# Will this change to a Trainium2 kernel pass its check?

The kernel runs 3 model parts in a row (whispe, codegen350, persimmon) on the 8 cores of one Trainium2 chip. It is written with Tile and Bass and kept as a source tree under src/, which a build step joins into one file. The check builds it, runs it in the instruction-level simulator with the race detector on, and compares the outputs with a reference. The source before the change passes.

## The change

~~~diff
--- a/src/schedule.py
+++ b/src/schedule.py
@@ -97,14 +97,13 @@
     drain(merge, fold)
     c_setup.place(env, c)
     up, p_fold = w_mlp.up(env, w, 2), p_setup.fold(env, p, const)
-    play(up)
+    play((p_fold, 4), (up, 2))
     w_mlp.finish(env, w, 1, 6)
     norm = {b: c_norm.norm_in(env, c, pool, w.y0, b, (4, 7)[b]) for b in (1, 0)}
-    play((p_fold, 2), norm[1], p_fold)
+    play(norm[1], up, norm[1], up)
+    drain(norm[1])
     w_mlp.finish(env, w, 0, 5)
-    play(norm[1], p_fold, norm[0])
-    drain(norm[1])
-    play(norm[0], p_fold)
+    play(norm[0], (p_fold, 2), norm[0], (p_fold, 2))
     drain(norm[0], p_fold, up, w_mlp.down(env, w, 2, part(env, 0)))
 def codegen(env, const, pool, w, c, p):
     project = c_qkv.Project(env, c, pool)
~~~

## Review

The diff moves steps of p_fold, up and norm[1] around w_mlp.finish in src/schedule.py. This read starts from the hunk: which calls come before line 97?

~~~text
$ cat -n src/schedule.py | sed -n '1,80p'
1	from src.codegen350 import attention as c_attention
2	from src.codegen350 import mlp as c_mlp
3	from src.codegen350 import norm_in as c_norm
4	from src.codegen350 import qkv as c_qkv
5	from src.codegen350 import setup as c_setup
6	from src.common.env import ACT, BF16, P, RANKS
7	from src.common.exchange import Exchange
8	from src.common.order import chain, drain, play, weave
9	from src.common.stream import Stream
10	from src.common.vectors import BiasRows
11	from src.persimmon import finish as p_finish
12	from src.persimmon import mlp as p_mlp
13	from src.persimmon import norm_in as p_norm
14	from src.persimmon import setup as p_setup
15	from src.whispe import attention as w_attention
16	from src.whispe import merge as w_merge
17	from src.whispe import mlp as w_mlp
18	from src.whispe import norm_in as w_norm
19	from src.whispe import qkv as w_qkv
20	from src.whispe import setup as w_setup
21	def run(env, stack, const, pool):
22	    env.stream, env.bias = Stream(env), BiasRows(env, const, 1024)
23	    w, c, p = w_setup.load(env, const), c_setup.load_small(env, const), p_setup.load_small(env, const)
24	    c_setup.load(env, c)
25	    env.exchange = Exchange(env, stack, 28)
26	    w_setup.place(env, w)
27	    with env.tc.manual_schedule():
28	        env.consts.warm(env, 26)
29	        att = whispe_front(env, const, pool, w)
30	        w_setup.place_hidden(env, w)
31	        whispe_attention(env, const, pool, w, c, p, att)
32	        whispe_mlp(env, const, pool, w, c, p)
33	        codegen(env, const, pool, w, c, p)
34	        persimmon(env, w, c, p)
35	def part(env, n):
36	    return env.arena.place(f"part{n % 2}", [P, RANKS, 256], BF16)
37	def whispe_front(env, const, pool, w):
38	    norm, project, warm = w_norm.NormIn(env, w, pool), w_qkv.Project(env, w), env.consts.warm
39	    w_setup.turn_gains(env, w, const)
40	    norm.moments(0)
41	    norm.normalize(0)
42	    norm.moments(1)
43	    norm.normalize(1)
44	    for tt in (2, 3, 4):
45	        norm.moments(tt)
46	    norm.turn(0, 2)
47	    warm(env, 2)
48	    norm.affine(0)
49	    w_setup.turn(env, w, const)
50	    norm.normalize(2)
51	    norm.normalize(3)
52	    norm.moments(5)
53	    project.turned("k", 0)
54	    project.turned("q", 0)
55	    project.values(0)
56	    norm.turn(1, 2)
57	    norm.affine(1)
58	    norm.normalize(4)
59	    norm.normalize(5)
60	    project.turned("k", 1)
61	    project.turned("q", 1)
62	    project.values(1)
63	    norm.turn(2, 2)
64	    warm(env, 3)
65	    norm.affine(2)
66	    project.turned("k", 2)
67	    att = w_attention.attention(env, w, pool, (2, 3, 0, 1, 4, 5))
68	    play(att)
69	    project.values(2)
70	    project.turned("q", 2)
71	    return att
72	def whispe_attention(env, const, pool, w, c, p, att):
73	    fold = w_setup.fold(env, w, const)
74	    play((att, 2), fold)
75	    for _ in range(8):
76	        play(att, fold)
77	    c_setup.widen(env, c)
78	    merge = w_merge.merge(env, w, pool, 0)
79	    play(merge, (att, 2))
80	    env.consts.warm(env, 8, 5)
~~~

Lines 1 to 80 show the front phases, with part placed in env.arena; the bodies of play and drain are in src/common/order.py and were not shown. This read asks for the rest of src/schedule.py: what surrounds the hunk and what follows the final drain?

~~~text
$ cat -n src/schedule.py | sed -n '81,150p'
81	    drain(merge, att, fold)
82	    c_setup.turn(env, c, const)
83	    p_setup.turn(env, p, const)
84	    env.consts.table(env, ACT.Gelu_apprx_tanh)
85	    env.consts.warm(env, 3, 5)
86	def whispe_mlp(env, const, pool, w, c, p):
87	    p_setup.load(env, p, "w_up", env.consts.probe(env, env.exchange.inbox.h[1][:, 0, 0, :]))
88	    w_mlp.up_hot(env, w, 1)
89	    fold = c_setup.fold(env, c, const)
90	    for _ in w_mlp.up(env, w, 0):
91	        play((fold, 3))
92	    merge = w_merge.merge(env, w, pool, 1)
93	    play(merge)
94	    for b in (1, 0):
95	        for _ in w_mlp.down(env, w, b, part(env, 1 - b)):
96	            play((fold, 2), merge)
97	    drain(merge, fold)
98	    c_setup.place(env, c)
99	    up, p_fold = w_mlp.up(env, w, 2), p_setup.fold(env, p, const)
100	    play(up)
101	    w_mlp.finish(env, w, 1, 6)
102	    norm = {b: c_norm.norm_in(env, c, pool, w.y0, b, (4, 7)[b]) for b in (1, 0)}
103	    play((p_fold, 2), norm[1], p_fold)
104	    w_mlp.finish(env, w, 0, 5)
105	    play(norm[1], p_fold, norm[0])
106	    drain(norm[1])
107	    play(norm[0], p_fold)
108	    drain(norm[0], p_fold, up, w_mlp.down(env, w, 2, part(env, 0)))
109	def codegen(env, const, pool, w, c, p):
110	    project = c_qkv.Project(env, c, pool)
111	    drain(project.run(1))
112	    c_mlp.up_hot(env, c, 1)
113	    env.consts.table(env, ACT.Exp)
114	    keys = project.run(0, False)
115	    play(keys)
116	    p_setup.load(env, p, "w_down", project.last)
117	    drain(keys, p_setup.scale(env, p))
118	    down = [c_mlp.Down(env, c, b, part(env, b)) for b in (0, 1)]
119	    weave(c_attention.attention(env, c, pool, 1), down[1].mlp())
120	    drain(down[1].attention())
121	    add = p_setup.add(env, p)
122	    queries = project.queries(0)
123	    play(queries, (add, 2))
124	    drain(queries)
125	    att = c_attention.attention(env, c, pool, 0)
126	    play((att, 2), add, att)
127	    c_mlp.finish(env, c, w.y0, 1, 7)
128	    p_setup.place(env, p)
129	    y1 = c.y1[:, :, 32:64]
130	    norm = p_norm.norm_in(env, p, pool, y1, 6)
131	    play(norm)
132	    play(att)
133	    up = c_mlp.up(env, c, 0)
134	    play(norm, att)
135	    drain(norm)
136	    p_finish.send_residual(env, p, y1)
137	    drain(att, add, up, down[0].mlp())
138	    w_mlp.finish(env, w, 2, 3)
139	    drain(down[0].attention())
140	    w_mlp.rows_out(env, w, 1)
141	def persimmon(env, w, c, p):
142	    p_mlp.up(env, p)
143	    p_finish.take_residual(env, p)
144	    for half in range(2):
145	        p_mlp.down(env, p, 0, half)
146	    c_mlp.finish(env, c, w.y0, 0, 6)
147	    c_mlp.rows_out(env, c, 7)
148	    finish = [p_finish.Finish(env, p, tt, 2 + tt) for tt in range(2)]
149	    p_mlp.down(env, p, 1, 0)
150	    for half in range(2):
~~~

The hunk of the diff uses play, drain, w_mlp.up, w_mlp.finish, p_setup.fold and c_norm.norm_in. This listing of src/common/order.py asks how many generator steps each play argument advances.

~~~text
$ grep -rnE . src/common/order.py
1:def play(*line):
2:    for item in line:
3:        stage, n = item if isinstance(item, tuple) else (item, 1)
4:        for _ in range(n):
5:            if hasattr(stage, "__next__"):
6:                next(stage, None)
7:            else:
8:                stage()
9:def drain(*stages):
10:    for stage in stages:
11:        for _ in stage:
12:            pass
13:def chain(*stages):
14:    for stage in stages:
15:        if hasattr(stage, "__next__"):
16:            yield from stage
17:        else:
18:            made = stage()
19:            if hasattr(made, "__next__"):
20:                yield from made
21:            else:
22:                yield
23:def weave(main, *others, every=1, first=0):
24:    rest = chain(*others)
25:    for n, _ in enumerate(main):
26:        if n >= first and (n - first) % every == every - 1:
27:            next(rest, None)
28:    drain(rest)
~~~

An argument (stage, n) advances a generator n steps and a bare one advances one step, so the changed first play runs four p_fold steps and two up steps where one up step stood alone. This read follows p_setup from the diff: which tiles and banks do the p_fold steps use?

~~~text
$ cat -n src/persimmon/setup.py | sed -n '1,75p'
1	from src.common.env import ALU, BF16, F32, P
2	from src.common.fold import add_high, fold_bias, scale_high
3	from src.common.vectors import load_rows, turn_rows
4	from src.persimmon import config as C
5	class State:
6	    pass
7	def load_small(env, const):
8	    st = State()
9	    w = lambda n: env.ins["persimmon_" + n]
10	    sec = env.stream.section("persimmon_small")
11	    st.rows, st.spans = load_rows(const, sec, {k: w(k) for k in ("g_m", "b_m", "b_up")}, "p", None)
12	    env.bias.add_load(sec, "p.b_down", w("b_down"), None)
13	    sec.issue()
14	    return st
15	def load(env, st, name, behind=None):
16	    sec = env.stream.section(f"persimmon_{name}")
17	    setattr(st, name, sec.weight(f"p.{name}", env.ins["persimmon_" + name], 8))
18	    sec.issue(behind=behind)
19	def turn(env, st, const):
20	    st.cols = turn_rows(env, const, env.arena.bank(3, [P, 128], BF16, "cols"), st.rows, st.spans, "p")
21	def fold(env, st, const):
22	    ps = env.arena.bank(1, [P, C.HT], F32, "fold")
23	    yield from fold_bias(env, ps, st.w_up, st.cols.exact("b_m"))
24	    st.b_up = const.tile([P, C.HT], F32, name="p_b_up")
25	    env.nc.vector.tensor_tensor(st.b_up[:], ps[:], st.cols.col("b_up"), op=ALU.add)
26	def scale(env, st):
27	    return scale_high(env, st.w_up, st.cols.col("g_m"))
28	def add(env, st):
29	    return add_high(env, st.w_up, st.cols.col("g_m"))
30	def place(env, st):
31	    a = env.arena
32	    st.hid = a.place("p.hid", [P, C.HT, C.TOKENS], BF16)
33	    st.xn_own = a.place("p.xn_own", [P, C.KH, C.BLOCK], BF16)
34	    st.twice = a.place("p.twice", [P, 2, C.KH, C.BLOCK], BF16)
35	    st.x_flat = a.place("p.x_flat", [P, 2, C.TOKENS], BF16)
36	    st.y2 = a.place("p.y2", [P, C.TT, C.COLS], BF16)
~~~

The order.py listing showed that step counts are literal. This read follows w_mlp from the diff: which banks do the steps of up, finish and down write?

~~~text
$ cat -n src/whispe/mlp.py | sed -n '1,80p'
1	from src.common.arena import Banks
2	from src.common.env import ACT, ALU, BF16, F32, P, RANKS
3	from src.common.hot import Hot, hidden_jobs
4	from src.common.mlp import Partial, hidden, total
5	from src.whispe import config as C
6	def up(env, st, b, banks=(0, 1)):
7	    def gelu(t, ps):
8	        env.nc.scalar.activation(st.hid[b][:, t, :], ps, ACT.Gelu_apprx_tanh, bias=st.b_up[:, t : t + 1])
9	    return hidden(env, Banks(env.arena, banks, "w_up"), st.w_up, lambda kt: env.exchange.inbox.h[b][:, :, kt, :], C.HT, gelu)
10	def up_hot(env, st, b):
11	    def gelu(t, engine, ps):
12	        return engine.activation(st.hid[b][:, t, :], ps, ACT.Gelu_apprx_tanh, bias=st.b_up[:, t : t + 1])
13	    src = env.exchange.inbox.h[b]
14	    jobs = hidden_jobs(st.w_up, lambda kt: src[:, :, kt, :], C.HT, gelu)
15	    Hot(env, f"w_up{b}", (0, 1), (env.nc.scalar,)).run(jobs, [st.w_up, src], [st.hid[b], st.b_up])
16	def down(env, st, b, part, banks=(2, 3, 4, 5)):
17	    terms = [(st.w_down[:, ht, :], st.hid[b][:, ht, :]) for ht in range(C.HT)]
18	    yield from Partial(env, Banks(env.arena, banks, "w_dn"), part, C.KT, ("dve", "act")).add(terms, True, True)
19	    env.exchange.scatter(env.exchange.inbox.parts[b][:], part[:].rearrange("p s f -> p (s f)"))
20	def finish(env, st, b, bank):
21	    own = slice(b * C.BLOCK, (b + 1) * C.BLOCK)
22	    ps = env.arena.bank(bank, [P, C.KT, C.BLOCK], F32, "w_sum")
23	    total(env, ps[:], env.exchange.inbox.parts[b][:].rearrange("p r (k i) -> p r k i", i=C.BLOCK), env.consts.ident)
24	    for ct in range(C.KT):
25	        env.bias.onto_features("w.b_down", ps[:, ct, :], ct, True)
26	    env.nc.vector.tensor_tensor(st.y0[:, :, own], ps[:], st.x1[:, :, own], op=ALU.add)
27	def rows_out(env, st, bank):
28	    nc, y0 = env.nc, env.exchange.inbox.y0
29	    ps = env.arena.bank(bank, [C.OWN, C.DIM], BF16, "w_rows")
30	    for kt in range(C.KT):
31	        nc.tensor.transpose(ps[:, kt * P : (kt + 1) * P], st.y0[:, kt, :], env.consts.ident[:])
32	    rows = env.arena.place("w.rows", [C.OWN, C.DIM], BF16)
33	    nc.scalar.copy(rows[:], ps[:])
34	    by_core = y0[:, :].rearrange("(b r i) n -> r b i n", r=RANKS, i=C.BLOCK)
35	    env.exchange.to_zero(y0[:, :], lambda r: by_core[r], rows[:], lambda: nc.sync.dma_start(env.outs[0][:, :], y0[:, :]))
~~~

The persimmon fold goes through fold_bias (persimmon/setup.py:23), imported from src/common/fold.py. What does one step of it issue, and where does it yield?

~~~text
$ grep -rnE . src/common/fold.py
1:from src.common.env import ALU, P
2:def fold_bias(env, ps, w, bias):
3:    k_tiles = w.shape[1]
4:    for t in range(w.shape[2] // P):
5:        for kt in range(k_tiles):
6:            env.nc.tensor.matmul(ps[:, t : t + 1], w[:, kt, t * P : (t + 1) * P], bias[:, kt : kt + 1], start=kt == 0, stop=kt == k_tiles - 1)
7:        yield
8:def fold_gain(env, w, gain, engine="dve"):
9:    for kt in range(w.shape[1]):
10:        if engine == "pool":
11:            env.nc.gpsimd.tensor_scalar(w[:, kt, :], w[:, kt, :], gain[:, kt : kt + 1], 1.0, op0=ALU.mult, op1=ALU.mult)
12:        else:
13:            env.nc.vector.tensor_scalar(w[:, kt, :], w[:, kt, :], gain[:, kt : kt + 1], None, op0=ALU.mult)
14:        yield
15:def scale_high(env, w, gain):
16:    half = w.shape[1] // 2
17:    for kt in range(half, 2 * half):
18:        env.nc.gpsimd.tensor_scalar(w[:, kt, :], w[:, kt, :], gain[:, kt : kt + 1], 1.0, op0=ALU.mult, op1=ALU.mult)
19:        yield
20:def add_high(env, w, gain):
21:    half = w.shape[1] // 2
22:    for kt in range(half):
23:        env.nc.vector.scalar_tensor_tensor(w[:, kt, :], w[:, kt, :], gain[:, kt : kt + 1], w[:, kt + half, :], op0=ALU.mult, op1=ALU.add)
24:        yield
~~~

p_fold allocates bank 1 at its first step (setup.py:22) and its final read of that bank, at line 25, comes only after all matmul steps; w_mlp.up defaults to banks 0 and 1 (mlp.py:6). Hazard A: up taking bank 1 while fold is open. Hazard B: norm banks 4 and 7 against finish 6 and 5. Hazard C: order of tiles placed in the arena. What does Banks, imported from src/common/arena.py, rotate?

~~~text
$ cat -n src/common/arena.py | sed -n '1,80p'
1	from concourse import mybir
2	BANK, FLOAT32 = 2048, mybir.dt.float32
3	BLOCKS = range(3)
4	def _row(base, *items):
5	    out = {}
6	    for name, size in items:
7	        out[name] = (base, size)
8	        base += size
9	    return out
10	def _end(row):
11	    return max(a + n for a, n in row.values())
12	_W1 = _row(0, ("w.w_k", 2048), ("w.w_q", 2048), ("w.w_v", 2048), ("w.w_o", 16384), ("w.w_up", 8192), ("w.w_down", 8192))
13	_W2 = _row(_end(_W1), ("c.w_kqv", 6144), ("c.w_o", 2048), ("c.w_up", 8192), ("c.w_down", 8192))
14	_W3 = _row(_end(_W2), ("p.w_up", 32768), ("p.w_down", 32768))
15	_HID = _row(0, *[(f"w.hid{b}", 2048) for b in BLOCKS])
16	_P_ACT = _row(_W1["w.w_o"][0], ("p.hid", 4096), ("p.xn_own", 512), ("p.twice", 1024))
17	_IN = _row(_end(_W3), ("in.mix0", 1024), ("in.mix1", 512), *[(f"in.h{b}", 4096) for b in BLOCKS], *[(f"in.parts{b}", 4096) for b in BLOCKS], ("in.cols", 1024))
18	_FRONT = _row(_end(_IN), *[(f"w.x{t}", 2048) for t in range(6)], ("w.q0", 1536), ("w.q1", 1536), ("w.k", 1536), ("w.v", 1536), ("w.h", 12288))
19	_SOFT = _row(_end(_IN), *[(f"w.p{i}", 1536) for i in BLOCKS], *[(f"w.pt{i}", 1536) for i in BLOCKS])
20	_C_ACT = _row(_end(_IN), ("c.h_own", 1024), ("c.q0", 1024), ("c.q1", 1024), ("c.k", 1024), ("c.v", 1024), ("c.mix", 1024), ("c.hid", 4096),
21	              *[(f"c.p{i}", 1024) for i in range(2)], *[(f"c.pt{i}", 1024) for i in range(2)], ("c.y1", 1024))
22	_TABLES = _row(_FRONT["w.h"][0], ("c.wide", 2048))
23	_PART = _row(_FRONT["w.h"][0], ("part0", 4096), ("part1", 4096), ("w.rows", 2048), ("c.rows", 2048))
24	_P_PART = _row(_PART["part0"][0], ("part00", 2048), ("part01", 2048), ("part10", 2048), ("part11", 2048))
25	_BACK = _row(_end(_FRONT), ("w.mix0", 1024), ("w.mix1", 512), ("w.x1", 3072), *[(f"w.h2_own{b}", 512) for b in BLOCKS], ("w.y0", 1536), ("w.own", 2048))
26	_P_BACK = _row(_end(_FRONT), ("p.x_flat", 1024), ("p.y2", 1024), ("p.pos0", 1024), ("p.pos1", 1024))
27	PLAN = {**_W1, **_W2, **_W3, **_HID, **_P_ACT, **_IN, **_FRONT, **_SOFT, **_C_ACT, **_TABLES, **_PART, **_P_PART, **_BACK, **_P_BACK}
28	class Arena:
29	    def __init__(self, env, stack):
30	        self.sbuf = stack.enter_context(env.tc.tile_pool(name="arena", bufs=1))
31	        self.psum = stack.enter_context(env.tc.psum_pool(name="banks", bufs=1))
32	    def place(self, name, shape, dtype):
33	        at, size = PLAN[name]
34	        n = {"bfloat16": 2, "float32": 4}[dtype.name]
35	        for d in shape[1:]:
36	            n *= d
37	        assert n <= size, (name, n, size)
38	        return self.sbuf.tile(list(shape), dtype, name=name.replace(".", "_"), offset=at)
39	    def bank(self, first, shape, dtype, name):
40	        return self.psum.tile(list(shape), dtype, name=name, tag=f"bank{first}_{name}", offset=first * BANK)
41	class Banks:
42	    def __init__(self, arena, firsts, name):
43	        self.arena, self.firsts, self.name, self.n = arena, firsts, name, 0
44	    def next(self):
45	        return self.firsts[self.n % len(self.firsts)]
46	    def take(self, shape, dtype):
47	        first = self.next()
48	        self.n += 1
49	        return self.arena.bank(first, shape, dtype, self.name)
50	class Ring:
51	    def __init__(self, arena, names):
52	        self.arena, self.names, self.n = arena, names, 0
53	    def take(self, shape, dtype):
54	        self.n += 1
55	        return self.arena.place(self.names[(self.n - 1) % len(self.names)], shape, dtype)
~~~

w_mlp.up returns hidden from src/common/mlp.py (mlp.py:4 and 9). At how many points does hidden yield, and when does each step take the next bank?

~~~text
$ cat -n src/common/mlp.py | sed -n '1,80p'
1	from src.common.env import F32, P
2	SPAN, BLOCK = 256, 32
3	def hidden(env, banks, w, src, tiles, evacuate):
4	    nc = env.nc
5	    k_tiles = w.shape[1]
6	    for t in range(tiles):
7	        ps = banks.take([P, SPAN], F32)
8	        for kt in range(k_tiles):
9	            nc.tensor.matmul(ps[:], w[:, kt, t * P : (t + 1) * P], src(kt), start=kt == 0, stop=kt == k_tiles - 1)
10	        evacuate(t, ps[:])
11	        yield
12	class Partial:
13	    def __init__(self, env, banks, part, tiles, engines):
14	        self.env, self.part, self.tiles, self.engines = env, part, tiles, engines
15	        self.banks, self.open = banks, {}
16	    def add(self, terms, first, last):
17	        nc = self.env.nc
18	        for pair in range(self.tiles // 2):
19	            ps = self.open.get(pair) or self.banks.take([P, 2, SPAN], F32)
20	            self.open[pair] = ps
21	            for j in range(2):
22	                out = slice((2 * pair + j) * P, (2 * pair + j + 1) * P)
23	                for n, (w, src) in enumerate(terms):
24	                    start = first and n == 0 and j == 0
25	                    nc.tensor.matmul(ps[:, j, :], w[:, out], src, start=start, stop=last and n == len(terms) - 1, skip_group_check=True)
26	            if last:
27	                self._evacuate(pair, ps)
28	            yield
29	    def _evacuate(self, pair, ps):
30	        nc = self.env.nc
31	        dst = self.part[:, :, 2 * pair * BLOCK : (2 * pair + 2) * BLOCK].rearrange("p s (j i) -> p j s i", j=2)
32	        src = ps[:].rearrange("p j (s i) -> p j s i", i=BLOCK)
33	        if self.engines[pair % len(self.engines)] == "act":
34	            nc.scalar.copy(dst, src)
35	        else:
36	            nc.vector.tensor_copy(dst, src)
37	def total(env, ps, parts, ident, more=(), start=True):
38	    terms = [parts[:, r, :] for r in range(8)] + list(more)
39	    for n, term in enumerate(terms):
40	        env.nc.tensor.matmul(ps, ident[:], term, start=start and n == 0, stop=False, skip_group_check=True)
~~~

persimmon fold yields once per 128 columns of w_up (fold.py:4-7), and up yields by C.HT of whispe. What are the HT values and related constants in the config files, which decide whether four steps end the fold?

~~~text
$ grep -rnE '\b(HT|HIDDEN|KT|KH|TT|BLOCK|TOKENS|DIM)\b.*=' src
src/common/mlp.py:2:SPAN, BLOCK = 256, 32
src/common/mlp.py:31:        dst = self.part[:, :, 2 * pair * BLOCK : (2 * pair + 2) * BLOCK].rearrange("p s (j i) -> p j s i", j=2)
src/whispe/config.py:2:TOKENS, DIM, HEADS, HEAD_DIM, HIDDEN = 768, 1024, 16, 64, 4096
src/whispe/config.py:5:BLOCK, BLOCKS = 32, 3
src/whispe/config.py:9:KT = DIM // 128
src/whispe/config.py:10:HT = HIDDEN // 8 // 128
src/whispe/config.py:11:TT = TOKENS // 128
src/whispe/norm_in.py:10:        self.mv = pool.tile([P, C.TT, 2], F32, name="mv", bufs=1)
src/whispe/norm_in.py:11:        self.rstd = pool.tile([P, C.TT], F32, name="rstd", bufs=1)
src/whispe/norm_in.py:12:        self.shift = pool.tile([P, C.TT], F32, name="shift", bufs=1)
src/whispe/setup.py:17:    st.g_a, st.b_a = (const.tile([P, C.KT], BF16, name=f"w_{n}") for n in ("g_a", "b_a"))
src/whispe/setup.py:49:    st.b_up = const.tile([P, C.HT], F32, name="w_b_up")
src/whispe/setup.py:54:    st.gain, st.bias = (const.tile([P, C.KT], F32, name=f"w_{n}_a32") for n in ("g", "b"))
src/whispe/merge.py:16:            nc.tensor.matmul(y[:, ct, :], st.w_o[:, r, ct * P : (ct + 1) * P], box.mix[g][:, r, :], start=False, stop=r == C.KT - 1, skip_group_check=True)
src/whispe/merge.py:17:    near = pool.tile([P, C.KT, last - first], BF16, name="x1_near", bufs=1)
src/whispe/attention.py:12:            units.append(Unit(st.q[h], st.k, st.v, h, C.HEAD_DIM, qt, C.TOKENS, False, lambda qt=qt: mixed(qt), h and qt in (order[3], order[-1])))
src/whispe/attention.py:21:        out, src = st.mix[g][:, first : first + 4, b * C.BLOCK : (b + 1) * C.BLOCK], mixed(u.qt)[:].rearrange("p (s i) -> p s i", s=4)
src/persimmon/config.py:2:TOKENS, DIM, HIDDEN, EPS = 256, 2048, 8192, 1e-5
src/persimmon/config.py:4:BLOCK = 32
src/persimmon/config.py:5:KH = HALF // 128
src/persimmon/config.py:6:KT = DIM // 128
src/persimmon/config.py:7:HT = HIDDEN // 8 // 128
src/persimmon/config.py:10:TT = TOKENS // 128
src/persimmon/setup.py:24:    st.b_up = const.tile([P, C.HT], F32, name="p_b_up")
src/codegen350/config.py:2:TOKENS, DIM, HEADS, HEAD_DIM, HIDDEN, ROTATED = 512, 1024, 16, 64, 4096, 32
src/codegen350/config.py:5:BLOCK, BLOCKS = 32, 2
src/codegen350/config.py:8:KT = DIM // 128
src/codegen350/config.py:9:HT = HIDDEN // 8 // 128
src/codegen350/config.py:10:TT = TOKENS // 128
src/codegen350/setup.py:17:        st.tables[n] = const.tile([P, C.TT, C.ROTATED // 2], BF16, name=f"{n}_rows")
src/codegen350/setup.py:43:    st.cos, st.sin = (const.tile([P, C.TOKENS], BF16, name=f"c_{n}") for n in ("cos", "sin"))
src/codegen350/setup.py:54:    st.bias = const.tile([P, 3 + C.HT], F32, name="c_bias")
~~~

The persimmon HT is 8192 / 8 / 128 = 8, so four steps leave the fold half done; whispe HT is 4096 / 8 / 128 = 4. Banks sends the second up step to bank 1 while fold holds it, under a different tag at the same offset (arena.py:40). How does the library treat two tags of one pool at one explicit offset, and when is the older tile released?

~~~text
$ grep -rnE 'overlap|releas|deadlock|same (offset|address)|explicit offset|offset=' docs
(library or docs, not printed)
~~~

The grep pointed to docs/trainium-docs/programming-models/02-tile.md:29-48, where hand-placed tiles are said to be allowed to overlap with added waits. Which accesses does a new tile's first write wait for?

~~~text
$ cat -n docs/trainium-docs/programming-models/02-tile.md | sed -n '26,85p'
(library or docs, not printed)
~~~

The 02-tile.md lines say that the first write of a tile waits for the last use of earlier-written tiles on its bytes. The hunk runs under tc.manual_schedule (schedule.py:27). Does that mode keep each engine in program order, so that the second up matmul cannot move behind the remaining fold matmuls?

~~~text
$ grep -rnE 'manual_schedule|[Dd]eadlock detected' docs/trainium-docs/programming-models
(library or docs, not printed)
~~~

Yes: the lines of 02-tile.md (184 and 206) keep every engine in written order in a manual region without an engine list, and say that a slot freed only by a later instruction of the same engine stops the compile. Hazard A likely fires on bank 1. Hazards B and C, the norm banks and SBUF placements, stay open, since norm_in was not read. Does the check of the changed kernel stop on this cycle?

## Verdict

1. The change replaces play(up) at src/schedule.py:100 by play((p_fold, 4), (up, 2)), and plays up again between the norm[1] steps.
2. p_fold takes bank 1 at its first step (persimmon/setup.py:22). It yields once per 128 columns (fold.py:4-7), and HT is 8192 / 8 / 128 = 8, so after four steps four matmul groups and the vector read of ps at setup.py:25 are still to be written.
3. up uses banks (0, 1) (whispe/mlp.py:6), and hidden takes one per step (common/mlp.py:6-11): step 0 on bank 0, step 1 on bank 1. The step 1 tile and the fold tile both start at offset 2048, under different tags (arena.py:40).
4. Before, one up step ran on bank 0 and the rest came in the last drain, where p_fold stands ahead of up, so bank 1 had seen its last fold use.
5. Now the first matmul of up's step 1 must wait for the last use of fold (02-tile.md:48). That use depends on four PE groups written later. The region is tc.manual_schedule() without an engine list (schedule.py:27), so PE keeps the written order (02-tile.md:184). This cycle weighs most and likely fires.
6. Open: norm_in's banks against finish's 6 and 5, and its SBUF tiles, were not read. They are weighed as secondary, since the build likely stops first.

Forecast: deadlock.

## The check

~~~text
tile_stack_whispe_codegen350_persimmon.py: 33 modules, 1266 lines
E   concourse.bass_interp.DeadlockException: Deadlock detected!
E   Tile w_up_1629 (needed by I-1630, InstMatmult from src/common/mlp.py:9) is waiting for a slot of tag 'bank1_w_up' of pool 'banks' (bufs=1); live tiles on the bytes of that tag's free slots: fold_1554.
E   If tiles on the same bytes must be live at the same time, give one of them other bytes, for example with offset= or a larger ring window.
Core 0 deadlocked waiting for tile slot w_up_1629 (space=PSUM, bytes=262144, tag=Some("bank1_w_up_banks_105")) in I-1630
(cores stuck: [0]; every core's waits and its program are in check.log)
1 failed
~~~

## Finding the cause

The build stopped as a deadlock: w_up_1629, needed by the matmul of src/common/mlp.py:9, waits on fold_1554 for tag bank1_w_up. One way out is to give fold a bank that is free for its whole life. Which banks are named across src/, in calls to bank and Banks?

~~~text
$ grep -rnE '\.bank\(|Banks\(|banks=|bank=|norm_in\(|psum_pool|space=' src
src/schedule.py:102:    norm = {b: c_norm.norm_in(env, c, pool, w.y0, b, (4, 7)[b]) for b in (1, 0)}
src/schedule.py:129:    norm = p_norm.norm_in(env, p, pool, y1, 6)
src/common/arena.py:31:        self.psum = stack.enter_context(env.tc.psum_pool(name="banks", bufs=1))
src/common/arena.py:49:        return self.arena.bank(first, shape, dtype, self.name)
src/common/hot.py:5:        self.banks = [env.arena.bank(b, [P, 512], F32, f"hot_{name}") for b in banks]
src/common/consts.py:19:    def warm(self, env, n, bank=7):
src/common/consts.py:20:        ps = env.arena.bank(bank, [P, 512], F32, "warm") if n else None
src/common/consts.py:25:    def probe(self, env, ap, bank=7):
src/common/consts.py:26:        ps = env.arena.bank(bank, [P, ap.shape[1]], F32, "probe")
src/whispe/norm_in.py:9:        self.banks = Banks(env.arena, range(4), "turn")
src/whispe/mlp.py:6:def up(env, st, b, banks=(0, 1)):
src/whispe/mlp.py:9:    return hidden(env, Banks(env.arena, banks, "w_up"), st.w_up, lambda kt: env.exchange.inbox.h[b][:, :, kt, :], C.HT, gelu)
src/whispe/mlp.py:16:def down(env, st, b, part, banks=(2, 3, 4, 5)):
src/whispe/mlp.py:18:    yield from Partial(env, Banks(env.arena, banks, "w_dn"), part, C.KT, ("dve", "act")).add(terms, True, True)
src/whispe/mlp.py:22:    ps = env.arena.bank(bank, [P, C.KT, C.BLOCK], F32, "w_sum")
src/whispe/mlp.py:29:    ps = env.arena.bank(bank, [C.OWN, C.DIM], BF16, "w_rows")
src/whispe/setup.py:47:    ps = env.arena.bank(7, [P, C.HT], F32, "fold")
src/whispe/setup.py:58:    st.cols = turn_rows(env, const, env.arena.bank(7, [P, 128], BF16, "cols"), st.rows, st.spans, "w")
src/whispe/merge.py:8:    y = env.arena.bank(7, [P, C.KT, last - first], F32, "w_y")
src/whispe/merge.py:20:    sums = env.arena.bank(5, [P, 2, last - first], F32, "w_ln")
src/whispe/attention.py:8:    pipe = Pipeline(env, pool, Banks(a, (0, 2), "w_s"), Banks(a, (4,), "w_t"), *rings)
src/whispe/attention.py:15:            banks[qt] = a.bank(6, [P, P], F32, "w_m")
src/whispe/qkv.py:7:        self.banks = Banks(env.arena, (4, 5, 6, 7), "qkv")
src/persimmon/norm_in.py:4:def norm_in(env, st, pool, y1, bank):
src/persimmon/norm_in.py:5:    sums = env.arena.bank(bank, [P, 2, C.BLOCK], F32, "p_ln")
src/persimmon/setup.py:20:    st.cols = turn_rows(env, const, env.arena.bank(3, [P, 128], BF16, "cols"), st.rows, st.spans, "p")
src/persimmon/setup.py:22:    ps = env.arena.bank(1, [P, C.HT], F32, "fold")
src/persimmon/finish.py:14:        self.ps = env.arena.bank(bank, [P, C.COLS], F32, "p_sum")
src/codegen350/norm_in.py:4:def norm_in(env, st, pool, y0, b, bank):
src/codegen350/norm_in.py:6:    sums = env.arena.bank(bank, [P, 2, C.BLOCK], F32, "c_ln")
src/codegen350/mlp.py:11:    return hidden(env, Banks(env.arena, (0, 1), "c_up"), st.w_up, lambda kt: env.exchange.inbox.h[b][:, :, kt, :], C.HT, gelu)
src/codegen350/mlp.py:21:        self.sum = Partial(env, Banks(env.arena, (4, 5, 6, 7), "c_dn"), part, C.KT, ("dve", "act"))
src/codegen350/mlp.py:31:    ps = env.arena.bank(bank, [P, C.KT, C.BLOCK], F32, "c_sum")
src/codegen350/mlp.py:38:    ps = env.arena.bank(bank, [C.OWN, C.DIM], BF16, "c_rows")
src/codegen350/setup.py:42:    st.cols = turn_rows(env, const, env.arena.bank(3, [P, 128], BF16, "cols"), st.rows, st.spans, "c")
src/codegen350/setup.py:45:        turned = env.arena.bank(3, [P, C.TT, P], BF16, "table")
src/codegen350/setup.py:51:    ps = env.arena.bank(3, [P, 3 + C.HT], F32, "fold")
src/codegen350/attention.py:8:    pipe = Pipeline(env, pool, Banks(a, (0, 1), "c_s"), Banks(a, (2,), "c_t"), *rings)
src/codegen350/attention.py:9:    both = a.bank(3, [P, 2, P], F32, "c_m")
src/codegen350/qkv.py:7:        self.banks = Banks(env.arena, (0, 1), "c_qkv")
(42 lines in all)
~~~

The failed allocation is settled by the build message. The norm_in generator from schedule.py:102 runs inside the life of fold; which banks does it use?

~~~text
$ cat -n src/codegen350/norm_in.py | sed -n '1,70p'
1	from src.common.env import F32, P
2	from src.common.norms import norm_columns
3	from src.codegen350 import config as C
4	def norm_in(env, st, pool, y0, b, bank):
5	    x, box = y0[:, :, b * C.BLOCK : (b + 1) * C.BLOCK], env.exchange.inbox
6	    sums = env.arena.bank(bank, [P, 2, C.BLOCK], F32, "c_ln")
7	    send = lambda _: env.exchange.gather(box.h[b][:].rearrange("p r k i -> p r (k i)"), st.h_own[:, b, :, :].rearrange("p k i -> p (k i)"))
8	    yield from norm_columns(env, pool, sums, {0: st.h_own[:, b, :, :]}, x, x, C.EPS, send)
~~~

norm_in uses the bank passed by schedule.py:102, 4 or 7, so the bank list shows no other bank 2 user between line 97 and w_mlp.down at line 107. The change also puts the gather of norm[1] ahead of finish(0, 5). What orders gathers and arrivals in the exchange?

~~~text
$ cat -n src/common/exchange.py | sed -n '1,80p'
1	from concourse import mybir
2	from concourse.libnrt import PhysicalAddress, get_dma_mask_from_physical, logical_to_physical_core_id
3	from src.common.env import BF16, P, RANKS
4	GROUPS = [list(range(RANKS))]
5	class Inbox:
6	    def __init__(self, env):
7	        a, nc = env.arena, env.nc
8	        self.mix = [a.place(f"in.mix{g}", [P, RANKS, n], BF16) for g, n in enumerate((64, 32))]
9	        self.h = [a.place(f"in.h{b}", [P, RANKS, 8, 32], BF16) for b in range(3)]
10	        self.parts = [a.place(f"in.parts{b}", [P, RANKS, 256], BF16) for b in range(3)]
11	        self.cols = a.place("in.cols", [P, RANKS, 2, 32], BF16)
12	        self.y0 = nc.dram_tensor("y0_all", [768, 1024], BF16)
13	        self.y1 = nc.dram_tensor("y1_all", [512, 1024], BF16)
14	    def all(self):
15	        return [*self.mix, *self.h, *self.parts, self.cols, self.y0, self.y1]
16	class Exchange:
17	    def __init__(self, env, stack, sems):
18	        self.env, self.inbox, self.used = env, Inbox(env), 0
19	        self.cc = stack.enter_context(env.tc.collective(replica_groups=GROUPS, shared_outs=[t[:] for t in self.inbox.all()], sems=sems))
20	    def _slot(self):
21	        self.used += 1
22	        return self.cc.sems[self.used - 1]
23	    def gather(self, every, mine):
24	        slot = self._slot()
25	        inc = self.cc.remote_dma_broadcast_einops(every, mine, remote_sem=slot, repeat="R p f -> S p R f")
26	        self.cc.wait_inc(slot, inc, acquire=[every])
27	    def scatter(self, every, mine):
28	        slot = self._slot()
29	        inc = self.cc.remote_dma_broadcast_einops(every, mine, remote_sem=slot, rearrange="R p (S f) -> S p R f")
30	        self.cc.wait_inc(slot, inc, acquire=[every])
31	    def to_zero(self, whole, slot_of, mine, store):
32	        sem = self._slot()
33	        for arm in self.arms(mybir.EngineType.Pool):
34	            rank = arm.logical % RANKS
35	            me, zero = (logical_to_physical_core_id(x, arm.node_id_4, trn_type="TRN2") for x in (arm.logical, arm.logical - rank))
36	            to = PhysicalAddress.from_phys(zero)
37	            self.cc.remote_dma(slot_of(rank), mine, remote_sem=sem, pid=to.pnc, routing_id=to.rid, dma_engine_mask=get_dma_mask_from_physical(me, zero))
38	            if rank == 0:
39	                self.cc.wait_inc(sem, arrivals(), acquire=[whole])
40	        for arm in self.arms(mybir.EngineType.SP):
41	            if arm.logical % RANKS == 0:
42	                store()
43	    def arms(self, engine):
44	        return self.env.tc.SwitchCoreId([engine], n=256)
45	def arrivals():
46	    phys = [logical_to_physical_core_id(x, 0, trn_type="TRN2") for x in range(RANKS)]
47	    return sum(bin(get_dma_mask_from_physical(p, phys[0])).count("1") for p in phys)
~~~

The norm_in lines delegate every step to norm_columns of src/common/norms.py. Which engine, pool tiles and yields does norm_columns have, and in which step does it call send?

~~~text
$ grep -rnE . src/common/norms.py
1:from src.common.env import ACT, ALU, BF16, F32, P
2:CHUNK = 512
3:def row_moments(env, pool, mv, x):
4:    nc = env.nc
5:    rows, cols = x.shape
6:    n = cols // CHUNK
7:    stats = pool.tile([rows, n, nc.vector.BN_STATS_DIM], F32, name="ln_stats")
8:    for c in range(n):
9:        nc.vector.bn_stats(stats[:, c, :], x[:, c * CHUNK : (c + 1) * CHUNK])
10:    nc.vector.bn_aggr(mv, stats[:])
11:def affine_columns(env, out, turned, gain, bias, engine):
12:    if engine == "act":
13:        env.nc.scalar.activation(out, turned, ACT.Identity, bias=bias, scale=gain)
14:    else:
15:        env.nc.vector.tensor_scalar(out, turned, gain, bias, op0=ALU.mult, op1=ALU.add)
16:def norm_columns(env, pool, sums, outs, x, x_bf16, eps, sent, then=ACT.Gelu_apprx_tanh):
17:    nc = env.nc
18:    _, tiles, n = x.shape
19:    dim = tiles * P
20:    wide = [P, tiles, n]
21:    env.consts.table(env, ACT.Sqrt)
22:    for t in range(tiles):
23:        nc.tensor.matmul(sums[:, 0, :], env.consts.ones[:], x_bf16[:, t, :], start=t == 0, stop=t == tiles - 1)
24:    yield
25:    c = pool.tile(wide, F32, name="lc_c", bufs=1)
26:    nc.vector.scalar_tensor_tensor(c[:], sums[:, 0, :].unsqueeze(1).broadcast_to(wide), -1.0 / dim, x, op0=ALU.mult, op1=ALU.add)
27:    sq = pool.tile(wide, BF16, name="lc_sq", bufs=1)
28:    nc.vector.tensor_tensor(sq[:], c[:], c[:], op=ALU.mult)
29:    for t in range(tiles):
30:        nc.tensor.matmul(sums[:, 1, :], env.consts.ones[:], sq[:, t, :], start=t == 0, stop=t == tiles - 1)
31:    yield
32:    std, scale = (pool.tile([P, n], F32, name=f"lc_{k}", bufs=1) for k in ("std", "scale"))
33:    nc.scalar.activation(std[:], sums[:, 1, :], ACT.Sqrt, bias=eps_tile(env, pool, eps), scale=1.0 / dim)
34:    env.consts.table(env, then)
35:    nc.vector.reciprocal(scale[:], std[:])
36:    for first, out in outs.items():
37:        part = slice(first, first + out.shape[2])
38:        nc.vector.tensor_tensor(out, c[:, :, part], scale[:, part].unsqueeze(1).broadcast_to(list(out.shape)), op=ALU.mult)
39:        sent(first)
40:def eps_tile(env, pool, eps):
(47 lines in all)
~~~

norm_columns calls consts.table with Sqrt at its first step and with Gelu only after its second yield (norms.py:21 and 34), while the changed play runs up steps with Gelu between. The slots of exchange.py:20-22 go out in call order, which the hunk leaves unchanged. What does consts.table issue?

~~~text
$ cat -n src/common/consts.py | sed -n '1,60p'
1	from concourse.masks import make_causal_mask, make_identity
2	from src.common.env import ALU, BF16, F32, P
3	MASKED = -1e30
4	class Consts:
5	    def __init__(self, env, pool):
6	        nc, self.pool = env.nc, pool
7	        self.ident = pool.tile([P, P], BF16, name="ident")
8	        make_identity(nc, self.ident[:])
9	        self.mask = pool.tile([P, P], BF16, name="causal")
10	        make_causal_mask(nc, self.mask[:], mask_val=MASKED)
11	        self.ones = pool.tile([P, P], BF16, name="ones")
12	        nc.vector.memset(self.ones[:], 1.0)
13	        self.zeros = pool.tile([P, 512], BF16, name="zeros")
14	        nc.vector.memset(self.zeros[:], 0.0)
15	        self.spare, self.one = (pool.tile([P, 1], F32, name=n) for n in ("spare", "one"))
16	        nc.vector.memset(self.one[:], 1.0)
17	        self.minus_half = pool.tile([P, 4], F32, name="minus_half")
18	        nc.vector.memset(self.minus_half[:], -0.5)
19	    def warm(self, env, n, bank=7):
20	        ps = env.arena.bank(bank, [P, 512], F32, "warm") if n else None
21	        for _ in range(n):
22	            env.nc.tensor.matmul(ps[:], self.zeros[:, :P], self.zeros[:], start=True, stop=True)
23	    def table(self, env, func):
24	        env.nc.scalar.activation(self.spare[:], self.minus_half[:, :1], func, scale=0.0, bias=self.one[:])
25	    def probe(self, env, ap, bank=7):
26	        ps = env.arena.bank(bank, [P, ap.shape[1]], F32, "probe")
27	        return env.nc.tensor.matmul(ps[:], self.ident[:], ap, start=True, stop=True)
28	def make_pair_swap(env, pool, ident, heads, head_dim, rotated):
29	    nc = env.nc
30	    swap = pool.tile([P, P], BF16, name="pair_swap")
31	    nc.vector.memset(swap[:], 0.0)
32	    for h in range(heads):
33	        span = slice(h * head_dim, h * head_dim + rotated)
34	        src = ident[:, span].rearrange("p (j two) -> p j two", two=2)
35	        dst = swap[:, span].rearrange("p (j two) -> p j two", two=2)
36	        nc.vector.tensor_copy(dst[:, :, 1], src[:, :, 0])
37	        nc.vector.tensor_scalar(dst[:, :, 0], src[:, :, 1], -1.0, None, op0=ALU.mult)
38	    return swap
~~~

The finish steps call env.bias.onto_features with names such as w.b_down (whispe/mlp.py:25), and p.b_down loads into the same BiasRows (persimmon/setup.py:12). Does the bias helper hold any bank?

~~~text
$ cat -n src/common/vectors.py | sed -n '1,70p'
1	from src.common.env import BF16, F32, P
2	class Columns:
3	    def __init__(self, tile, exact, spans):
4	        self.tile, self.bf16, self.spans = tile, exact, spans
5	    def col(self, name, t=None):
6	        a, b = self.spans[name]
7	        return self.tile[:, a:b] if t is None else self.tile[:, a + t : a + t + 1]
8	    def exact(self, name):
9	        a, b = self.spans[name]
10	        return self.bf16[:, a:b]
11	def load_rows(pool, section, vectors, name, queue):
12	    spans, at = {}, 0
13	    for key, ap in vectors.items():
14	        n = ap.shape[0] // P
15	        spans[key] = (at, at + n)
16	        at += n
17	    assert at <= P, (name, at)
18	    rows = pool.tile([at, P], BF16, name=f"{name}_rows")
19	    section.group(rows, [(rows[spans[k][0] : spans[k][1], :], ap.rearrange("(n p) -> n p", p=P)) for k, ap in vectors.items()], queue)
20	    return rows, spans
21	def turn_rows(env, pool, bank, rows, spans, name):
22	    at = rows.shape[0]
23	    env.nc.tensor.transpose(bank[:, :at], rows[:], env.consts.ident[:at, :at])
24	    tile, exact = (pool.tile([P, at], d, name=f"{name}_cols{d.name}") for d in (F32, BF16))
25	    env.nc.vector.tensor_copy(tile[:], bank[:, :at])
26	    env.nc.vector.tensor_copy(exact[:], bank[:, :at])
27	    return Columns(tile, exact, spans)
28	class BiasRows:
29	    def __init__(self, env, pool, width):
30	        self.env, self.tile, self.at = env, pool.tile([97, width], BF16, name="bias_rows"), {}
31	    def add_load(self, section, name, ap, queue):
32	        at = self.at[name] = 32 * len(self.at), ap.shape[0]
33	        section.group(self.tile, [(self.tile[at[0] : at[0] + 1, : at[1]], ap.rearrange("(o n) -> o n", o=1))], queue)
34	    def onto_features(self, name, ps, t, stop):
35	        at, _ = self.at[name]
36	        ones = self.env.consts.ones[at : at + 1, : ps.shape[1]]
37	        self.env.nc.tensor.matmul(ps, self.tile[at : at + 1, t * P : (t + 1) * P], ones, start=False, stop=stop, skip_group_check=True)
38	    def onto_tokens(self, name, ps, stop):
39	        at, n = self.at[name]
40	        self.env.nc.tensor.matmul(ps, self.env.consts.ones[at : at + 1, :], self.tile[at : at + 1, :n], start=False, stop=stop, skip_group_check=True)
~~~

The lines show that consts.table only issues a scalar activation on the spare tile (consts.py:23-24) and that BiasRows takes no bank, so neither needs bank 2. The bank list shows whispe down as the next bank 2 user after fold, at the end of the drain. Does moving the persimmon fold to bank 2 let the build order all tiles?

The message names w_up_1629, for the matmul at src/common/mlp.py:9, waiting for bank1_w_up while fold_1554 is live. p_setup.fold takes bank 1 in its first step and reads it last at persimmon/setup.py:25, after 8 matmul groups. The changed line play((p_fold, 4), (up, 2)) writes four groups, then up's step 0 on bank 0 and step 1 on bank 1, by Banks over (0, 1). The four remaining fold groups come later on the same PE queue, which manual_schedule keeps in written order. So the up matmul waits for fold's last use, and that use stands behind it. Before the change, up's second step came after p_fold in the final drain.

~~~diff
--- a/src/persimmon/setup.py
+++ b/src/persimmon/setup.py
@@ -19,7 +19,7 @@
 def turn(env, st, const):
     st.cols = turn_rows(env, const, env.arena.bank(3, [P, 128], BF16, "cols"), st.rows, st.spans, "p")
 def fold(env, st, const):
-    ps = env.arena.bank(1, [P, C.HT], F32, "fold")
+    ps = env.arena.bank(2, [P, C.HT], F32, "fold")
     yield from fold_bias(env, ps, st.w_up, st.cols.exact("b_m"))
     st.b_up = const.tile([P, C.HT], F32, name="p_b_up")
     env.nc.vector.tensor_tensor(st.b_up[:], ps[:], st.cols.col("b_up"), op=ALU.add)
~~~

The build likely orders all tiles and the check likely passes: up uses banks 0 and 1, norm 4 and 7, finish 6 and 5, and w_mlp.down takes bank 2 only after the drain has finished p_fold. The interleaving of Gelu and Sqrt tables likely costs only time.

~~~text
tile_stack_whispe_codegen350_persimmon.py: 33 modules, 1266 lines
Relative error of output 0 in the simulator: 3.471e-03
Relative error of output 1 in the simulator: 5.095e-03
Relative error of output 2 in the simulator: 5.961e-03
1 passed
~~~

## Why

In src/schedule.py the changed play((p_fold, 4), (up, 2)) wrote four of the eight matmul groups of the persimmon fold on bank 1, then two steps of w_mlp.up, whose Banks over (0, 1) put the second step on bank 1 too. The other four groups and, behind them, the fold's last use, the vector read at src/persimmon/setup.py:25, were written later, inside tc.manual_schedule(). The build stopped: w_up_1629, needed by the matmul at src/common/mlp.py:9, waited for a slot while fold_1554 was live on its bytes. With the fold on bank 2 and nothing else altered, the check passed.

In these runs, the build deadlocked when an up step took bank 1 with the fold half written, and the check passed when that step came after the fold's last use or the fold lay on bank 2.

Read before the verdict: src/schedule.py:1-80, src/schedule.py:81-150, src/persimmon/setup.py:1-75, src/whispe/mlp.py:1-80, src/common/arena.py:1-80, src/common/mlp.py:1-80, docs/trainium-docs/programming-models/02-tile.md:26-85.
